# Will this change to a Trainium2 kernel pass its check?

The kernel runs 3 model parts in a row (ditl, mixerb, mamba370) on the 8 cores of one Trainium2 chip. It is written with Tile and Bass and kept as a source tree under src/, which a build step joins into one file. The check builds it, runs it in the instruction-level simulator with the race detector on, and compares the outputs with a reference. The source before the change passes.

## The change

~~~diff
--- a/src/schedule.py
+++ b/src/schedule.py
@@ -54,7 +54,7 @@
 def load_ditl(prog):
     vec = prog.sb("vec_b")
     vectors = vector_rows(vec, mixerb_loads.vectors(prog.ins)) + mamba_loads.vectors(prog, vec)
-    prog.stream.run("loads_ditl", ditl_loads.rest(prog) + [(vec, vectors)])
+    prog.stream.run("loads_ditl", ditl_loads.rest(prog) + [(vec, vectors)], after=prog.sb("mod_all_a"))
 def load_own(prog):
     vec = prog.sb("vec_b")
     prog.read_rank("pool")
~~~

## Review

The change adds after=prog.sb("mod_all_a") to the stream run of loads_ditl in src/schedule.py. What stands around load_ditl in that file, and in which order are the load functions called?

~~~text
$ cat -n src/schedule.py | sed -n '1,80p'
1	from src.common import consts
2	from src.common.loading import vector_rows
3	from src.common.program import Program
4	from src.ditl import ffn, finish
5	from src.ditl import loads as ditl_loads
6	from src.ditl import plan as ditl
7	from src.mamba370 import loads as mamba_loads
8	from src.mamba370 import plan as mamba
9	from src.mamba370 import setup as mamba_setup
10	from src.mixerb import loads as mixerb_loads
11	from src.mixerb import plan as mixer
12	from src.mixerb import sums as mixer_sums
13	def run(tc, ins, outs):
14	    prog = Program(tc, ins, outs)
15	    with tc.manual_schedule(), prog.exchange.open() as handle:
16	        prog.exchange.attach(handle)
17	        sb, exchange = prog.sb, prog.exchange
18	        prog.stream.run("loads_vectors", ditl_loads.vectors(prog), "act")
19	        prog.stream.run("loads_first", ditl_loads.first(prog))
20	        consts.first(prog)
21	        ditl.modulate(prog)
22	        load_own(prog)
23	        load_ditl(prog)
24	        ditl.begin(prog)
25	        ditl.attend(prog)
26	        consts.later(prog)
27	        ditl.project(prog)
28	        consts.columns(prog, "b", 7)
29	        first, rest = mixerb_loads.block(prog, 0)
30	        prog.stream.run("loads_tokens0", first, after=sb("mix_all_a"))
31	        prog.stream.run("loads_block0", rest, after=sb("h2_all_b"))
32	        ditl.feed_forward(prog)
33	        exchange.let_pass("y0_all_b")
34	        exchange.gather("y0_rest", sb("y0_b")[:, 6:8, :])
35	        load_later(prog)
36	        mixer.mix(prog, 0, sb("y0_all_b"))
37	        ffn.down(prog, "a")
38	        mixer.add(prog, 0, "x2", sb("x2_own"))
39	        exchange.let_pass("x2_all")
40	        exchange.scatter_parts("part_a")
41	        finish.store(prog, "b")
42	        mamba_setup.diagonals(prog)
43	        mixer.mix(prog, 1, sb("x2_all"))
44	        finish.finish(prog, "a")
45	        mixer.add(prog, 1, "y1", sb("y1"))
46	        mamba.share_stats(prog)
47	        exchange.let_pass("y1_all")
48	        exchange.gather("y0_a", sb("y0_a"))
49	        mamba_setup.fold_gain(prog)
50	        mamba.run(prog)
51	        mixer_sums.store(prog)
52	        finish.store(prog, "a")
53	        mamba.finish(prog)
54	def load_ditl(prog):
55	    vec = prog.sb("vec_b")
56	    vectors = vector_rows(vec, mixerb_loads.vectors(prog.ins)) + mamba_loads.vectors(prog, vec)
57	    prog.stream.run("loads_ditl", ditl_loads.rest(prog) + [(vec, vectors)])
58	def load_own(prog):
59	    vec = prog.sb("vec_b")
60	    prog.read_rank("pool")
61	    loads = ditl_loads.sliced(prog, consts.dram(prog.nc)) + [(vec, mamba_loads.own_taps(prog, vec))]
62	    prog.stream.run("loads_own", loads, "pool")
63	def load_later(prog):
64	    prog.read_rank("sp")
65	    loads = sum(mixerb_loads.block(prog, 1), []) + mamba_loads.all_of(prog) + mamba_loads.own_values(prog)
66	    prog.stream.run("loads_later", loads, after=prog.sb("y0_all_b"))
~~~

Where in src/ do mod_all_a, loads_ditl and the after argument of the stream appear?

~~~text
$ grep -rnE 'mod_all_a|loads_ditl|after=|load_ditl' src
src/schedule.py:23:        load_ditl(prog)
src/schedule.py:30:        prog.stream.run("loads_tokens0", first, after=sb("mix_all_a"))
src/schedule.py:31:        prog.stream.run("loads_block0", rest, after=sb("h2_all_b"))
src/schedule.py:54:def load_ditl(prog):
src/schedule.py:57:    prog.stream.run("loads_ditl", ditl_loads.rest(prog) + [(vec, vectors)])
src/schedule.py:66:    prog.stream.run("loads_later", loads, after=prog.sb("y0_all_b"))
src/common/stream.py:13:    def run(self, name, loads, queue="sp", after=None):
src/common/memory_map.py:137:_put("mod_all_a", [128, 8, 16], F32, "boot", "end", at=164_864)
src/common/exchange.py:2:    "mod_a": "mod_all_a", "mod_b": "mod_all_b",
~~~

The lines showed load_own and load_ditl after ditl.modulate and before ditl.begin, and mod_all_a placed at 164_864 and named as an exchange target. What does Stream.run do with after, and which queue holds the wait?

~~~text
$ cat -n src/common/stream.py | sed -n '1,80p'
1	RING = {"sp": 5, "act": 4, "pool": 3}
2	class Queue:
3	    def __init__(self, tc, name, engine):
4	        self.engine = engine
5	        self.sems = [tc.alloc_semaphore(f"stream_{name}{i}") for i in range(RING[name])]
6	        self.paced = tc.alloc_semaphore(f"paced_{name}")
7	        self.issued, self.landed = 0, [0] * RING[name]
8	class Stream:
9	    def __init__(self, prog):
10	        self.prog = prog
11	        tc, nc = prog.tc, prog.nc
12	        self.queues = {n: Queue(tc, n, e) for n, e in (("sp", nc.sync), ("act", nc.scalar), ("pool", nc.gpsimd))}
13	    def run(self, name, loads, queue="sp", after=None):
14	        q, done = self.queues[queue], {}
15	        start = list(q.landed)
16	        with self.prog.tc.tile_critical(name=name, done=done):
17	            if after is not None:
18	                q.engine.keepalive_nop([q.engine.lower_ap(after[:])]).then_inc(q.paced, 1)
19	                done[(q.paced, 1)] = [after[:]]
20	            for tensor, pieces in loads:
21	                i = q.issued % len(q.sems)
22	                if q.landed[i] > start[i]:
23	                    q.engine.wait_ge(q.sems[i], q.landed[i] - start[i])
24	                for dst, src in pieces:
25	                    q.engine.dma_start(dst, src).then_inc(q.sems[i], 16)
26	                    q.landed[i] += 16
27	                done.setdefault((q.sems[i], q.landed[i] - start[i]), []).append(tensor[:])
28	                q.issued += 1
~~~

Exchange maps mod_a to mod_all_a in src/common/exchange.py line 2. What starts it, and which semaphores count it?

~~~text
$ cat -n src/common/exchange.py | sed -n '1,80p'
1	BUFFER = {
2	    "mod_a": "mod_all_a", "mod_b": "mod_all_b",
3	    "mix_b": "mix_all_b", "mix_a": "mix_all_a",
4	    "h2_b": "h2_all_b", "h2_a": "h2_all_a",
5	    "part_b_0": "part_all_b_0", "part_b_1": "part_all_b_1", "part_a_0": "part_all_a_0", "part_a_1": "part_all_a_1",
6	    "y0_b": "y0_all_b", "y0_rest": "y0_rest_b", "y0_a": "y0_all_a",
7	    "partm0_0": "partm_all_0", "partm0_1": "partm_all_1", "x2": "x2_all",
8	    "partm1_0": "partm_all_0", "partm1_1": "partm_all_1", "y1": "y1_all",
9	    "rms": "rms_all", "partu_0": "partu_all_0", "partu_1": "partu_all_1",
10	    "y2_0": "part_all_b_0", "y2_1": "part_all_b_1",
11	}
12	class Exchange:
13	    def __init__(self, prog):
14	        self.prog = prog
15	        self.slot = {name: i for i, name in enumerate(BUFFER)}
16	    def open(self):
17	        outs = [self.prog.sb(name)[:] for name in dict.fromkeys(BUFFER.values())]
18	        return self.prog.tc.collective(replica_groups=[list(range(8))], sems=len(BUFFER), shared_outs=outs)
19	    def attach(self, handle):
20	        self.handle = handle
21	    def _send(self, name, mine, **pattern):
22	        sem, every = self.handle.sems[self.slot[name]], self.prog.sb(BUFFER[name])
23	        inc = self.handle.remote_dma_broadcast_einops(every[:], mine[:], remote_sem=sem, **pattern)
24	        self.handle.wait_inc(sem, inc, acquire=[every[:]])
25	    def gather(self, name, mine):
26	        dims = " ".join("abcd"[: len(mine.shape) - 1])
27	        self._send(name, mine, repeat=f"R p {dims} -> S p R {dims}")
28	    def scatter(self, name, mine):
29	        dims = " ".join("abcd"[: len(mine.shape) - 2])
30	        self._send(name, mine, rearrange=f"R p S {dims} -> S p R {dims}")
31	    def gather_rows(self, name, mine):
32	        self._send(name, mine, repeat="R p w t -> S p w R t")
33	    def scatter_parts(self, name):
34	        for half in ("_0", "_1"):
35	            self.scatter(name + half, self.prog.sb(name + half))
36	    def let_pass(self, buffer):
37	        nc = self.prog.nc
38	        nc.gpsimd.keepalive_nop([nc.gpsimd.lower_ap(self.prog.sb(buffer)[:])])
~~~

src/schedule.py calls ditl_loads.rest, ditl.modulate and others. Which files does src/ hold?

~~~text
$ wc -l src/*
    1 src/NAME
  206 src/build.py
   27 src/common/arena.py
   14 src/common/banks.py
   48 src/common/consts.py
    4 src/common/elementwise.py
   38 src/common/exchange.py
    7 src/common/idle.py
   39 src/common/lanes.py
   13 src/common/loading.py
  152 src/common/memory_map.py
   66 src/common/mlp.py
   20 src/common/norms.py
   46 src/common/own_norm.py
   28 src/common/program.py
    9 src/common/softmax.py
   31 src/common/store.py
   28 src/common/stream.py
   59 src/ditl/attention.py
    7 src/ditl/config.py
   23 src/ditl/ffn.py
   30 src/ditl/finish.py
   20 src/ditl/fold.py
   35 src/ditl/loads.py
   46 src/ditl/mix.py
   51 src/ditl/mod.py
   38 src/ditl/norm1.py
    7 src/ditl/norm2.py
   27 src/ditl/own.py
   33 src/ditl/plan.py
   42 src/ditl/proj.py
   60 src/ditl/qkv.py
    8 src/main.py
   18 src/mamba370/config.py
   18 src/mamba370/conv.py
   62 src/mamba370/decay.py
   30 src/mamba370/loads.py
   52 src/mamba370/mixing.py
   22 src/mamba370/norm.py
   51 src/mamba370/out.py
   61 src/mamba370/plan.py
   35 src/mamba370/proj.py
   30 src/mamba370/setup.py
   13 src/mixerb/channel_mix.py
   51 src/mixerb/channel_norm.py
   12 src/mixerb/config.py
   21 src/mixerb/loads.py
   12 src/mixerb/plan.py
   28 src/mixerb/sums.py
   55 src/mixerb/token_mix.py
   32 src/mixerb/token_norm.py
   66 src/schedule.py
 1932 total
~~~

Stream.run puts a nop on the chosen queue that reads after and increments paced. What does src/ditl/mod.py make for modulate to send, and on which engines?

~~~text
$ cat -n src/ditl/mod.py | sed -n '1,51p'
1	from concourse import mybir
2	from src.common import idle
3	ALU, X = mybir.AluOpType, mybir.AxisListType.X
4	BANK, COND_BANK = 6, 4
5	FIRST = {"a": 0, "b": 16}
6	def project(prog, sec, part, free=None):
7	    nc, sb, pe, act = prog.nc, prog.sb, prog.pe, prog.act
8	    w, cond, mine, ps = sb("w_mod_" + part), sb("cond"), sb("mod_mine_" + part), prog.banks.f32(BANK)
9	    n = mine.shape[1]
10	    if part == "a":
11	        idle.table(prog, "silu")
12	        row, col = sb("cond_in"), prog.banks.f32(COND_BANK)[:, 0:1]
13	        m = pe.up(nc.tensor.matmul(col, row[:], sb("ones_row")[0:1, 0:1], start=True, stop=True))
14	        sec.free(m, row, sb("ones_row"))
15	        act.after(m)
16	        m = act.up(nc.scalar.activation(cond[:], col, mybir.ActivationFunctionType.Silu))
17	        sec.free(m, prog.banks.pair(COND_BANK // 2))
18	        pe.after(m)
19	    pe.after(free)
20	    for g in range(n):
21	        inst = nc.tensor.matmul(ps[:, g : g + 1], w[:, g * 128 : (g + 1) * 128], cond[:], start=True, stop=True)
22	    m = pe.up(inst)
23	    sec.free(m, w, cond)
24	    act.after(m)
25	    m = act.up(nc.scalar.copy(mine[:], ps[:, 0:n]))
26	    sec.free(m, mine, prog.banks.pair(BANK // 2))
27	    if part == "a":
28	        idle.table(prog, "exp")
29	    return m
30	def add_up(prog, sec, part):
31	    nc, sb, dve = prog.nc, prog.sb, prog.dve
32	    every, first = sb("mod_all_" + part), FIRST[part]
33	    out = sb("mod")[:, first : first + every.shape[2]]
34	    dve.after(dve.up(nc.vector.tensor_reduce(out, every[:].rearrange("p r g -> p g r"), X, ALU.add)))
35	    m = dve.up(nc.vector.tensor_tensor(out, out, sb("col_m")[:, first : first + every.shape[2]], ALU.add))
36	    sec.free(m, every, sb("col_m"), sb("mod"))
37	    return m
38	def first(prog):
39	    with prog.section("mod_a") as sec:
40	        project(prog, sec, "a")
41	def add_rest(prog):
42	    with prog.section("mod_sum") as sec:
43	        add_up(prog, sec, "b")
44	def add_ones(prog):
45	    nc, col, pool = prog.nc, prog.sb("col_m"), prog.pool
46	    with prog.section("mod_ones") as sec:
47	        for c in (1, 4):
48	            m = pool.up(nc.gpsimd.tensor_scalar(col[:, 8 * c : 8 * c + 8], col[:, 8 * c : 8 * c + 8], 1.0, None, ALU.add))
49	        sec.free(m, col)
50	def view(prog):
51	    return prog.sb("mod")[:].rearrange("p (c t) -> p c t", c=6)
~~~

Stream.run issues the pieces of each load in turn on one engine. Which tiles do ditl first, vectors, sliced and rest load?

~~~text
$ cat -n src/ditl/loads.py | sed -n '1,35p'
1	import concourse.bass as bass
2	from src.common.loading import matrix, vector_rows
3	from src.ditl.config import B_DN, B_K, B_O, B_Q, B_UP
4	def vectors(prog):
5	    sb, ins = prog.sb, prog.ins
6	    names = (("b_q", B_Q, 1), ("b_k", B_K, 1), ("b_o", B_O, 8), ("b_up", B_UP, 4), ("b_down", B_DN, 8))
7	    return [
8	        (sb("cond_in"), [(sb("cond_in")[:], ins["ditl_cond"][:, :])]),
9	        (sb("b_v"), [(sb("b_v")[:], ins["ditl_b_v"][:].unsqueeze(0))]),
10	        (sb("vec_m"), vector_rows(sb("vec_m"), [(ins["ditl_b_mod"], 0, 48)])),
11	        (sb("vec_a"), vector_rows(sb("vec_a"), [(ins["ditl_" + name], row, n) for name, row, n in names])),
12	    ]
13	def first(prog):
14	    sb, ins = prog.sb, prog.ins
15	    out = [(sb("w_mod_a"), [(sb("w_mod_a")[:], ins["ditl_w_mod"][:, 0:2048])])]
16	    out += [(sb(f"x{j}"), [(sb(f"x{j}")[:], ins["ditl_x"][j * 128 : (j + 1) * 128, :])]) for j in range(4)]
17	    return out + [matrix(sb("w_" + n), ins["ditl_w_" + n][:, :]) for n in "kqv"]
18	def rest(prog):
19	    sb, ins = prog.sb, prog.ins
20	    mod, w = sb("w_mod_b"), ins["ditl_w_mod"]
21	    parts = [(mod[:, i : i + 1024], w[:, 2048 + i : 3072 + i]) for i in range(0, 4096, 1024)]
22	    keys = (("w_o", "w_o"), ("w_up", "w_up"), ("w_dn", "w_down"))
23	    return [(mod, parts)] + [matrix(sb(name), ins["ditl_" + key][:, :], run=1024) for name, key in keys]
24	def sliced(prog, eye):
25	    sb, ins, pid = prog.sb, prog.ins, prog.rank["pool"]
26	    own = [(sb("xo")[32 * i : 32 * i + 32, :], ins["ditl_x"][bass.ds(pid * 32 + 256 * i, 32), :]) for i in range(2)]
27	    return [
28	        (sb("xo"), own),
29	        (sb("pick32"), [(sb("pick32")[:], eye[:, bass.ds(pid * 32, 32)].rearrange("(j p) c -> p j c", p=128))]),
30	    ]
31	def spec():
32	    cores = ("core_a", "core_b", "hbm")
33	    out = {"ditl_" + n: (None, cores) for n in ("cond", "w_q", "w_k", "w_v", "w_up")}
34	    out |= {"ditl_" + n: (cores,) for n in ("b_q", "b_k", "b_v", "b_up")}
35	    return out | {"ditl_w_mod": (cores, None), "ditl_w_down": (cores, None)}
~~~

The schedule calls ditl.begin, attend, project and feed_forward after the loads. How does src/ditl/plan.py order its instructions?

~~~text
$ cat -n src/ditl/plan.py | sed -n '1,33p'
1	from src.common import consts
2	from src.ditl import attention, ffn, finish, fold, mod, norm1, own, proj, qkv
3	def modulate(prog):
4	    mod.first(prog)
5	    prog.exchange.gather("mod_a", prog.sb("mod_mine_a"))
6	def begin(prog):
7	    consts.columns(prog, "m", 7)
8	    mod.add_ones(prog)
9	    norm1.normalize(prog)
10	    qkv.project(prog)
11	def attend(prog):
12	    attention.attend(prog)
13	    prog.exchange.scatter("mix_b", prog.sb("mixT_b"))
14	    prog.exchange.gather("mod_b", prog.sb("mod_mine_b"))
15	    prog.exchange.scatter("mix_a", prog.sb("mixT_a"))
16	    mod.add_rest(prog)
17	    own.biases(prog)
18	def project(prog):
19	    proj.project(prog, "b")
20	    proj.norm(prog, "b")
21	    prog.exchange.gather("h2_b", prog.sb("h2_b"))
22	    fold.fold(prog)
23	    proj.project(prog, "a")
24	def feed_forward(prog):
25	    sb, exchange = prog.sb, prog.exchange
26	    ffn.up(prog, "b")
27	    ffn.down(prog, "b")
28	    exchange.scatter_parts("part_b")
29	    proj.norm(prog, "a")
30	    exchange.gather("h2_a", sb("h2_a"))
31	    finish.finish(prog, "b")
32	    exchange.gather("y0_b", sb("y0_b")[:, 0:6, :])
33	    ffn.up(prog, "a")
~~~

src/ditl/mod.py and plan.py showed the sender of mod_a fed by w_mod_a and cond_in, not by rest(). stream.py hands done to tile_critical. Which pages in docs/ describe done, critical sections and their semaphores?

~~~text
$ grep -rnE 'tile_critical|done=|keepalive_nop' docs
(library or docs, not printed)
~~~

The grep pointed to 02-tile.md lines 118 to 170 for critical sections and done. What are the rules on semaphore values across sections, an early reached value, and drains?

~~~text
$ cat -n docs/trainium-docs/programming-models/02-tile.md | sed -n '114,172p'
(library or docs, not printed)
~~~

02-tile.md showed that, with done, Tile holds an instruction of the body back until earlier work on the tensors that it accesses is done, and adds the count of a listed semaphore at the section's entry to the body's own wait_ge. Hazards named: a block of SP on mod_all_a, the paced count, the stream ring counts, and w_mod_b, w_o, w_up, w_dn or vec_b read too early. Which lines of tile.py define wait_inc, acquire and shared_outs?

~~~text
$ grep -rnE 'wait_inc|acquire=|shared_outs' lib/concourse/tile.py
(library or docs, not printed)
~~~

The grep pointed to tile.py lines 727 to 800 for wait_inc. Which engine waits there, and can a reader on SP take the wait?

~~~text
$ cat -n lib/concourse/tile.py | sed -n '727,806p'
(library or docs, not printed)
~~~

tile.py lines 727 to 806 showed that the marker of wait_inc on a slot that is not a kept semaphore executes nothing by default and that later reads on this core of the buffers in acquire wait for the arrivals, so SP takes the wait itself. Do the delayed loads stay ordered?

## Verdict

1. Change: stream.py 17-19 now issues, ahead of the DMAs of loads_ditl on SP, a nop that reads mod_all_a and adds 1 to paced_sp. Before, these loads followed loads_first without it.
2. Deadlock, the heaviest risk: SP waits for mod_a from the cores. Its send is traced earlier (schedule.py 21, plan.py 5). mod.py 8-25 makes it from w_mod_a, cond_in and ones_row: w_mod_a comes by loads.py 15 (loads_first, ahead on SP), cond_in by loads.py 8 (ACT queue). No tile of rest() feeds it. vec_b is also loaded in part by loads_own on the Pool queue; the wait_inc marker does not execute on Pool (exchange.py 24). No cycle.
3. Early reads: w_mod_b is read by the matmul of mod.py 21. Stream.run lists each loaded tile in done, and Tile adds the reader's wait; a later arrival delays the matmul on PE.
4. paced_sp: loads_tokens0, loads_block0 and loads_later use it too. Each body adds exactly 1 and lists 1; values in done count from the section's entry.
5. Ring counts: eight loads in loads_first, then five on slots 3, 4, 0, 1, 2, each once, so no wait_ge; unchanged.
6. Open: Tile's Rust ordering is known from its documentation, not from source; likely sound.

Forecast: passes.

## The check

~~~text
tile_stack_ditl_mixerb_mamba370.py: 50 modules, 1777 lines
Relative error of output 0 in the simulator: 2.345e-03
Relative error of output 1 in the simulator: 5.201e-03
Relative error of output 2 in the simulator: 6.734e-03
1 passed
~~~

## What the pass rests on

The check passed with the delayed loads; the verdict had left Tile's internal ordering open and a pass does not settle that. The order of the gather of mod_a ahead of load_ditl in src/schedule.py lines 21 to 23 is the guard to weigh. Which lines of bass.py name keepalive_nop or an uninitialized read?

~~~text
$ grep -rnE 'keepalive_nop|clobber_nop|KeepAlive|[Uu]ninitialized' lib/concourse/bass.py
(library or docs, not printed)
~~~

Which files of the library name an uninitialized read or a keepalive nop?

~~~text
$ grep -rnE 'uninitialized|keepalive' lib/concourse
(library or docs, not printed)
~~~

The grep named bass_primitives_rust.pyi line 177 for keepalive_nop and a flag check_uninitialized_reads in bass_interp_rust.pyi line 453; it did not show how a nop's operand is checked. What does the stub at lines 165 to 200 say about the operand?

~~~text
$ cat -n lib/concourse/bass_primitives_rust.pyi | sed -n '165,200p'
(library or docs, not printed)
~~~

tile.py line 898 uses a keepalive_nop for held writers. How does the collective order it, and the peers' writes, against a read by this core?

~~~text
$ cat -n lib/concourse/tile.py | sed -n '880,959p'
(library or docs, not printed)
~~~

The stub showed the signature of keepalive_nop without how its operand is checked, and tile.py 880 to 950 did not show how a peer's write is ordered behind a read on this core; both stay open. The order of gather and nop is therefore set aside. Does the safety of the delayed loads rest on the counts in done, as stream.py line 27 lists them?

The change delays w_mod_b, w_o, w_up, w_dn and vec_b behind the arrival of mod_a. Stream.run line 27 lists each of them at the count its own DMAs reach, and from this list Tile gives the readers their wait. The patch lists these tiles, in loads_ditl alone, at paced_sp 1, which the nop reaches before the DMAs start, and keeps the ring counts without tiles. The section attention would then read w_mod_b on PE (mod.py line 21) with no order to its DMA; the kernel should fail with a data race or read unwritten bytes.

~~~diff
--- a/src/common/stream.py
+++ b/src/common/stream.py
@@ -24,6 +24,7 @@
                 for dst, src in pieces:
                     q.engine.dma_start(dst, src).then_inc(q.sems[i], 16)
                     q.landed[i] += 16
-                done.setdefault((q.sems[i], q.landed[i] - start[i]), []).append(tensor[:])
+                listed = done.setdefault((q.sems[i], q.landed[i] - start[i]), [])
+                (done[(q.paced, 1)] if name == "loads_ditl" else listed).append(tensor[:])
                 q.issued += 1
 
~~~

The build likely succeeds and the run stops with a RaceCondition between a DMA into w_mod_b on SP and the matmul on PE in the section attention; less likely, an uninitialized read there.

~~~text
tile_stack_ditl_mixerb_mamba370.py: 50 modules, 1778 lines
E   concourse.bass_interp.WorkerRaceCondition: Worker process crashed during simulation: 1 (exit code 1), 2 (exit code 1), 3 (exit code 1), 4 (exit code 1), 5 (exit code 1), 6 (exit code 1), 7 (exit code 1), 8 (exit code 1)
E   Worker 1 raised bass_rust.RaceCondition: Single-core race (core 0)
E   READ(timed_kernel/w_mod_b_129) without proper synchronization with prior op WRITE(timed_kernel/w_mod_b_129) that updates stream_sp3 to 32, but this READ only waited on stream_sp3 >= 16. The prior op is SDMA packets on HWDGE queue of SP (qSPDynamicHW) engines 0,1,2,3,4,5,6,7,8,9,10,11,12,13,14,15 (#8 on engine 0).
E   Prior Instruction I-361 :  SP DMACopy wait:S[stream_sp3]>=16 out=[dt.bfloat16@timed_kernel/w_mod_b_129_set:[[4096, 128], [1, 1024]]] in=[dt.bfloat16@ditl_w_mod_set+2048:[[6144, 128], [1, 1024]]] queue=qSPDynamicHW mode=Copy oob_is_err=True cce_op=AluOpType.bypass single_packet=False ant_dge_precooked=True  update:S[stream_sp3]+=16 layer=timed_kernel
E   Current Instruction I-769 :  PE Matmult wait:S[paced_sp]>=1 out=[dt.float32@pair3_set:[[1024, 128], [1, 1]]] in=[dt.bfloat16@timed_kernel/cond_116_set:[[1, 128], [1, 1]], dt.bfloat16@timed_kernel/w_mod_b_129_set:[[4096, 128], [1, 128]]] start_tensor_calc=True stop_tensor_calc=True tile_size=(128, 128) tile_position=(0, 0)  layer=timed_kernel
E   Prior WRITE AP: PhysicalAccessPattern(ap=[[4096, 128], [1, 1024]], offset=0, dtype=dt.bfloat16, dynamic_ap_info=None, memref='timed_kernel/w_mod_b_129', memsetref='timed_kernel/w_mod_b_129_set', shape_register=None, bass_ap=None)
E   Current READ AP: PhysicalAccessPattern(ap=[[4096, 128], [1, 128]], offset=0, dtype=dt.bfloat16, dynamic_ap_info=None, memref='timed_kernel/w_mod_b_129', memsetref='timed_kernel/w_mod_b_129_set', shape_register=None, bass_ap=None)
E   Shadow view of prior WRITE:202
E   Shadow view of current READ:420
E   Prior Instruction Traceback:
E     File "test_sim_stack_ditl_mixerb_mamba370.py", line 1161, in test_tile_stack_ditl_mixerb_mamba370
E       _rtest()
E     File "test_sim_stack_ditl_mixerb_mamba370.py", line 867, in test_tile_stack_ditl_mixerb_mamba370
E       _ret = tile_stack_ditl_mixerb_mamba370_kernel(tc, ins, outs)
E     File "src/main.py:8, in tile_stack_ditl_mixerb_mamba370_kernel
E       schedule__run(tc, ins, outs)
E     File "src/schedule.py:23, in schedule__run
E       schedule__load_ditl(prog)
E     File "src/schedule.py:57, in schedule__load_ditl
E       prog.stream.run("loads_ditl", ditl_loads__rest(prog) + [(vec, vectors)], after=prog.sb("mod_all_a"))
E     File "src/common/stream.py:25, in run
E       q.engine.dma_start(dst, src).then_inc(q.sems[i], 16)
E   Current Instruction Traceback:
E     File "test_sim_stack_ditl_mixerb_mamba370.py", line 1161, in test_tile_stack_ditl_mixerb_mamba370
E       _rtest()
E     File "test_sim_stack_ditl_mixerb_mamba370.py", line 867, in test_tile_stack_ditl_mixerb_mamba370
E       _ret = tile_stack_ditl_mixerb_mamba370_kernel(tc, ins, outs)
E     File "src/main.py:8, in tile_stack_ditl_mixerb_mamba370_kernel
E       schedule__run(tc, ins, outs)
E     File "src/schedule.py:25, in schedule__run
E       ditl_plan__attend(prog)
E     File "src/ditl/plan.py:12, in ditl_plan__attend
E       ditl_attention__attend(prog)
E     File "src/ditl/attention.py:31, in ditl_attention__attend
E       mixed.sent = ditl_mod__project(prog, sec, "b", mixed.sent)
E     File "src/ditl/mod.py:21, in ditl_mod__project
E       inst = nc.tensor.matmul(ps[:, g : g + 1], w[:, g * 128 : (g + 1) * 128], cond[:], start=True, stop=True)
E   caused by RuntimeError: in instruction I-769: OpDebugInfo(OpDebugInfoData { op_name: None, tensorizer_id: None, filename: Some("tile_stack_ditl_mixerb_mamba370.py"), lineno: Some(565), bass_funcname: Some("ditl_mod__project"), kernel_name: Some("test_tile_stack_ditl_mixerb_mamba370:timed_kernel"), 
E   (The other workers' errors are in this exception's `raised`, and on stderr.)
1 failed
~~~

## Why

The changed kernel passed. In src/common/stream.py a nop on SP that reads mod_all_a now stands ahead of the DMAs of loads_ditl, and line 27 still lists each loaded tile at the count its own DMAs reach. With those tiles listed at paced_sp 1 instead, all 8 workers crashed. Worker 1 raised RaceCondition: the PE matmul of src/ditl/mod.py line 21 waited for paced_sp >= 1 and read w_mod_b without order to the SP DMA that brings stream_sp3 to 32. The runs do not isolate why SP's wait closes no cycle: the gather of mod_a is traced before load_ditl, and no run changed that order. In these runs, tiles listed at their own DMAs' counts held, with or without the nop ahead, and listing those of loads_ditl at the nop's count failed.

Read before the verdict: src/schedule.py:1-80, src/common/stream.py:1-80, src/common/exchange.py:1-80, src/ditl/mod.py:1-51, src/ditl/loads.py:1-35, src/ditl/plan.py:1-33, docs/trainium-docs/programming-models/02-tile.md:114-172, lib/concourse/tile.py:727-806.
